# Will this change to a Trainium2 kernel pass its check?

The kernel runs 3 model parts in a row (dcn, ernie, nllbd) on the 8 cores of one Trainium2 chip. It is written with Tile and Bass and kept as a source tree under src/, which a build step joins into one file. The check builds it, runs it in the instruction-level simulator with the race detector on, and compares the outputs with a reference. The source before the change passes.

## The change

~~~diff
--- a/src/ernie/plan.py
+++ b/src/ernie/plan.py
@@ -15,11 +15,11 @@
         (
             KEEP,
             ("tab", "dcn", "a_o", [128, 2, 768], BF),
-            ("y_allA", "start", "b_down", [128, 8, 256], BF),
-            ("y_allB", "a_qkv", "b_down", [128, 8, 512], BF),
+            ("y_allA", "start", "a_down", [128, 8, 256], BF),
+            ("y_allB", "a_qkv", "end", [128, 8, 512], BF),
         ),
         (A_WORK, ("turn_rows", "start", "dcn", [128, 2, 6, 64], BF), ("turn_dup", "start", "dcn", [128, 2, 6, 64, 2], BF)),
-        (198 * KB, *((f"rows0_{i}", "a_o", "n_mlp", [128, 1024], BF) for i in range(2))),
+        (198 * KB, *((f"rows0_{i}", "a_o", "end", [128, 1024], BF) for i in range(2))),
         (
             0,
             ("root1B", "end", "end", [64, 8, 1024], BF),
@@ -30,8 +30,8 @@
     return blocks(
         (
             at(0),
-            ("kA", "a_qkv", "n_cross", [128, 256], BF),
-            ("vA", "a_qkv", "n_cross", [128, 2, 128], BF),
+            ("kA", "a_qkv", "n_self", [128, 256], BF),
+            ("vA", "a_qkv", "n_self", [128, 2, 128], BF),
             ("qA", "a_qkv", "a_attn", [128, 2, 256], BF),
             ("x0A", "a_qkv", "a_o", [128, 8, 32], BF),
             ("x1A", "a_o", "a_down", [128, 8, 32], F32),
@@ -74,7 +74,7 @@
     at = lambda kb: B_WORK + int(kb * KB)
     return blocks(
         (at(0), ("sq_yB", "a_o", "a_o", [128, 8, 512], BF)),
-        (at(0), ("shareB", "n_cross", "b_down", [128, 8, 8, 64], BF)),
+        (at(0), ("shareB", "n_self", "n_mlp", [128, 8, 8, 64], BF)),
         (
             at(8),
             ("rstdB", "a_o", "a_mlp", [128, 512], F32),
@@ -82,31 +82,31 @@
             *((f"rawB{i}", "a_o", "a_mlp", [128, 512], BF) for i in range(3)),
             ("prodB", "a_o", "a_mlp", [128, 2, 512], BF),
         ),
-        (at(8), ("partsB", "n_cross", "end", [128, 8, 512], BF)),
+        (at(8), ("partsB", "n_self", "end", [128, 8, 512], BF)),
         (
             at(21),
-            ("qB", "a_o", "n_cross", [128, 2, 512], BF),
-            ("kB", "a_o", "n_cross", [128, 512], BF),
+            ("qB", "a_qkv", "n_self", [128, 2, 512], BF),
+            ("kB", "a_qkv", "n_self", [128, 512], BF),
             ("vTB", "a_o", "a_mlp", [128, 512], BF),
-            ("vB", "a_mlp", "n_cross", [128, 4, 128], BF),
-            ("x0B", "a_o", "b_o", [128, 8, 64], BF),
-            *((f"{n}B{i}", "a_down", "n_cross", [128, 768], BF) for n in ("p", "pT") for i in range(2)),
-            *((f"statB{i}", "a_down", "n_cross", [128, 2], F32) for i in range(2)),
-            ("mixB", "a_down", "n_mlp", [128, 2, 512], BF),
+            ("vB", "a_qkv", "n_self", [128, 4, 128], BF),
+            ("x0B", "a_o", "n_cross", [128, 8, 64], BF),
+            *((f"{n}B{i}", "a_mlp", "n_self", [128, 768], BF) for n in ("p", "pT") for i in range(2)),
+            *((f"statB{i}", "a_mlp", "n_self", [128, 2], F32) for i in range(2)),
+            ("mixB", "a_mlp", "n_self", [128, 2, 512], BF),
         ),
         (
             at(36),
-            ("h2_allB", "n_mlp", "b_mlp", [128, 8, 512], BF),
-            ("x1B", "n_mlp", "end", [128, 8, 64], F32),
-            ("sqB", "n_mlp", "b_o", [128, 8, 64], BF),
-            ("rB", "n_mlp", "b_o", [128, 64], F32),
+            ("h2_allB", "n_cross", "n_mlp", [128, 8, 512], BF),
+            ("x1B", "n_cross", "end", [128, 8, 64], F32),
+            ("sqB", "n_cross", "n_cross", [128, 8, 64], BF),
+            ("rB", "n_cross", "n_cross", [128, 64], F32),
         ),
         (
             at(21),
-            ("h2B", "n_mlp", "b_o", [128, 8, 64], BF),
+            ("h2B", "n_cross", "n_cross", [128, 8, 64], BF),
         ),
-        (at(27), *((f"{n}B{i}", "b_mlp", "b_mlp", [128, 512], F32) for n in ("th", "g") for i in range(2))),
-        (at(22), ("hidB", "b_mlp", "b_down", [128, 3, 512], BF)),
+        (at(27), *((f"{n}B{i}", "n_mlp", "n_mlp", [128, 512], F32) for n in ("th", "g") for i in range(2))),
+        (at(22), ("hidB", "n_cross", "n_mlp", [128, 3, 512], BF)),
         (at(16), ("y1B", "end", "end", [128, 8, 64], BF), ("rows1B", "end", "end", [64, 1024], BF)),
     )
 def plan():
--- a/src/nllbd/plan.py
+++ b/src/nllbd/plan.py
@@ -13,9 +13,9 @@
         ),
         (
             190 * KB,
-            ("mem_rows", "a_qkv", "n_self", [128, 3, 1024], BF),
+            ("mem_rows", "a_qkv", "n_cross", [128, 3, 1024], BF),
         ),
-        (64 * KB, ("memT", "n_self", "n_cross", [128, 8, 384], BF)),
+        (64 * KB, ("memT", "n_cross", "n_cross", [128, 8, 384], BF)),
         (
             196 * KB,
             ("n_ck", "n_cross", "n_cross", [128, 384], BF),
--- a/src/schedule.py
+++ b/src/schedule.py
@@ -58,14 +58,14 @@
         output.rows_of_e(k, k.bank(4))
         send([k["rowsE"][:, :]])
     k.at("a_o")
-    beside("rA0 rA1 fg rA2 rA3")
+    beside("rA0 rA1 fg")
     with exchange.gather(k, k["h2_allA"][:, :, :], "a0") as send:
         tokens.out_residual(k, A, k.bank(0))
         beside("p0 scales")
         tokens.out_norm(k, A, k.bank(1))
         send(flat(k["h2A"]))
     k.at("a_mlp")
-    beside("p1 p2 p3 turns")
+    beside("p1 p2 p3 turns rA2")
     with exchange.swap(k, k["partsA"][:, :, :], "a1") as send:
         for m in range(3):
             both = k.bank(m)
@@ -75,48 +75,52 @@
         share.all_of(k, A, "hid W_down A", "w_down", k["hidA"], (3, 0, 1, 2))
         send(heads(k["shareA"]))
     k.at("a_down")
-    beside("v fq s0 s1 s2")
+    beside("v fq s0 s1 s2 s3 rA3")
     with exchange.gather(k, k["x3_all"][:, :, :], "a0") as send:
         tokens.down_residual(k, A, k.bank(0))
         send(flat(k["odd"]))
-    beside("s3 s4 s5")
+    beside("s4 s5 s6 s7")
     return root0
 def nllbd(k, beside, root0):
     mixed, b_v = k["n_mix_all"][:, :, :], k["n_bias"][:, V : V + 1]
     k.at("n_self")
     state.start(k)
     state.centred(k, "xn0", 0, gathered=True)
+    beside("s8")
     attend.own(k, (0, 1, 3))
     state.add_bias(k, "xn0", "nllbd_b_o")
     with exchange.gather(k, mixed, "a1") as send:
-        attend.attend(k, "self", k["n_k"], [k["n_v"][:, :]], 96, b_v, (0, 1), True, lambda: beside("s6"))
+        attend.attend(k, "self", k["n_k"], [k["n_v"][:, :]], 96, b_v, (0, 1), True, lambda: beside("s9"))
         send(k["n_mix"][:, :])
-    beside("s7 s8 m1")
+    beside("o0 o1 o2 o3 o4 send_o")
     state.project(k, "xn0", "xn1", "n_o", (0, 1))
     state.centred(k, "xn1", 0)
     k.at("n_cross")
-    beside("m2 fc rB0")
+    beside("x1 h2 send_h2 m1 m2 fc")
     attend.cross_query(k, (3, 1))
     state.add_bias(k, "xn1", "nllbd_b_co")
     values = [k["n_cv"][:, i, :] for i in range(3)]
     with exchange.gather(k, mixed, "a0") as send:
-        attend.attend(k, "cross", k["n_ck"], values, 384, k.column["nllbd_b_cv"], (0, 1), False, lambda: beside("s9"))
+        attend.attend(k, "cross", k["n_ck"], values, 384, k.column["nllbd_b_cv"], (0, 1), False, lambda: beside("rB0"))
         send(k["n_mix"][:, :])
-    beside("fu o0 o1 o2 o3 o4 send_o rB1")
+    beside("g0 u0 g1 fu")
     state.project(k, "xn1", "xn0", "n_co", (0, 1))
     k.at("n_mlp")
+    beside("a0 u1")
     state.centred(k, "xn0", 0)
+    beside("g2 a1")
     with exchange.swap(k, k["n_parts"][:, :, :], "a1") as send:
         nllbd_mlp.up(k, (0, 3, 1))
         state.add_bias(k, "xn0", "nllbd_b_down")
-        beside("x1 rB2")
+        beside("u2")
         nllbd_mlp.share(k, "xn0", (0, 1))
         send(k["n_part"][:, :, :])
-    beside("h2 send_h2 rB3")
+    beside("a2 d0 d1 d2 d3 d4 send_d")
     root = k["root2"][:, :, :]
     with exchange.gather(k, root, "a0") as send:
         nllbd_mlp.finish(k, (0, 1))
         send(k["y2rows"][:, :])
+    beside("rB1 rB2")
     nllbd_mlp.order(k)
     k.sp.dma_start(k.outs[2][:, :], k["y2out"][:, :])
     k.at("b_o")
@@ -124,14 +128,11 @@
     with exchange.to_root(k, [root1[:, :, :]], "r1a") as send:
         tokens.rows(k, A, k.bank(1))
         send([k["rows1A"][:, :]])
-    k.at("b_mlp")
-    beside("g0 u0 g1 a0 u1 g2 a1 u2 a2")
-    k.at("b_down")
-    beside("d0 d1 d2 d3 d4 send_d")
-    k.at("end")
+    beside("rB3")
     for _ in exchange.on_root(k):
         output.store_e(k, root0)
         k.sp.dma_start(k.outs[1][0:256, :].rearrange("(r t) f -> r t f", r=8), root1[:, :, :])
+    k.at("end")
 def vectors(k):
     with k.section("turn v1", "side", ["ident"]) as s:
         s.wait(k.pe, columns.turn(k, s, "v1", k.bank(3)))
~~~

## Review

The change moves side sections, lifetimes in two plan files and the order of beside calls in src/schedule.py. This read is to find out the old order of beside calls and which stage marks k.at sets in src/schedule.py.

~~~text
$ cat -n src/schedule.py | sed -n '1,80p'
1	from src.common import columns, consts, exchange
2	from src.common.arena import BF, Arena
3	from src.common.kernel import Kernel
4	from src.common.stream import Stream
5	from src.common.views import flat, heads, own_tokens
6	from src.dcn import layers, load, output
7	from src.dcn import plan as dcn_plan
8	from src.dcn.config import COLUMNS
9	from src.ernie import attend_a, mlp, project, share, tables, tokens, wave_b, weights
10	from src.ernie import plan as ernie_plan
11	from src.ernie.config import A
12	from src.nllbd import attend, memory, state
13	from src.nllbd import mlp as nllbd_mlp
14	from src.nllbd import plan as nllbd_plan
15	from src.nllbd import weights as nllbd_weights
16	from src.nllbd.config import OWN, SHARED, V
17	STAGES = "start dcn a_qkv a_attn a_e a_o a_mlp a_down n_self n_cross n_mlp b_o b_mlp b_down end".split()
18	TOTAL = 207 * 1024
19	TABLES = "natural_log_exp_and_others"
20	NLLB_CHUNKS = {"n_c": ("cq", "ck", "cv"), "n_qkv": ("q", "k", "v")}
21	def open_kernel(tc, ins, outs):
22	    constants, end = consts.plan(203 * 1024, 158 * 1024, "start", "end")
23	    tables = []
24	    for name, wide, rows_at, turned in (("v0", 4, 162, "dcn"), ("v1", 4, 140, "a_down"), ("v2", 1, 141, "a_down")):
25	        table, end = columns.plan(end, name, wide, rows_at * 1024, turned)
26	        tables.append(table)
27	    return Kernel(tc, ins, outs, Arena(tc, [dcn_plan.plan(), ernie_plan.plan(), nllbd_plan.plan(), constants, *tables], STAGES, TOTAL))
28	def stream_on(k, stream):
29	    chunks = lambda *names: [nllbd_weights.loads(k, name, NLLB_CHUNKS.get(name)) for name in names]
30	    stream.issue("ernie", weights.others(k), 2)
31	    with k.section("fetch v1") as s:
32	        columns.fetch(k, s, "v1", SHARED, k.sp)
33	        columns.fetch(k, s, "v2", OWN, k.sp)
34	    memory.fetch(k, k.sp)
35	    stream.issue("nllbd", chunks("n_c", "n_qkv", "n_o", "n_co", "n_up", "n_down"), 1)
36	def between(k, stream, sums):
37	    k.at("a_qkv")
38	    weights.fold(k, ["w_k", "w_v"], "ernie_g_a")
39	    own_tokens(k, stream.rank, A)
40	    stream_on(k, stream)
41	    with exchange.gather(k, k["y_allB"][:, :, :], "b") as send:
42	        project.scales(k, A, k.bank(3))
43	        output.join_rest(k, sums)
44	        project.wave_a(k, A)
45	        project.values(k, A, k.bank(0))
46	        k.at("a_attn")
47	        attend_a.weights(k, A)
48	        output.add_rest(k, (4, 5))
49	        send(flat(k["yB"]))
50	def ernie(k, stream, beside):
51	    with exchange.swap(k, k["partsA"][:, :, :], "a1") as send:
52	        attend_a.mix(k, A)
53	        share.all_of(k, A, "mix W_o A", "w_o", k["mixA"], (0, 1, 2, 3))
54	        send(heads(k["shareA"]))
55	    k.at("a_e")
56	    root0 = k.nc.dram_tensor("root0", [8, 64, 512], BF)
57	    with exchange.to_root(k, [root0[:, :, :]], "r0") as send:
58	        output.rows_of_e(k, k.bank(4))
59	        send([k["rowsE"][:, :]])
60	    k.at("a_o")
61	    beside("rA0 rA1 fg rA2 rA3")
62	    with exchange.gather(k, k["h2_allA"][:, :, :], "a0") as send:
63	        tokens.out_residual(k, A, k.bank(0))
64	        beside("p0 scales")
65	        tokens.out_norm(k, A, k.bank(1))
66	        send(flat(k["h2A"]))
67	    k.at("a_mlp")
68	    beside("p1 p2 p3 turns")
69	    with exchange.swap(k, k["partsA"][:, :, :], "a1") as send:
70	        for m in range(3):
71	            both = k.bank(m)
72	            mlp.products(k, A, m, both[:, :256], both[:, 256:])
73	            mlp.activate(k, A, m, both[:, :256], both[:, 256:])
74	        k.act.preload_act_table_set(TABLES)
75	        share.all_of(k, A, "hid W_down A", "w_down", k["hidA"], (3, 0, 1, 2))
76	        send(heads(k["shareA"]))
77	    k.at("a_down")
78	    beside("v fq s0 s1 s2")
79	    with exchange.gather(k, k["x3_all"][:, :, :], "a0") as send:
80	        tokens.down_residual(k, A, k.bank(0))
~~~

The two plan files carry lifetimes as pairs of stage names, and how they become memory is not known. This read is to find out how src/common/arena.py places tiles, and what it does when lifetimes at the same offset overlap.

~~~text
$ cat -n src/common/arena.py | sed -n '1,60p'
1	from math import prod
2	from concourse import mybir
3	BF, F32 = mybir.dt.bfloat16, mybir.dt.float32
4	KB = 1024
5	SIZE = {BF: 2, F32: 4}
6	class Arena:
7	    def __init__(self, tc, plans, stages, total):
8	        self.nc, self.stage = tc.nc, {s: i for i, s in enumerate(stages)}
9	        self.base = -(-self.nc.sbuf_base // 32) * 32
10	        self.guard = self.nc.sbuf_tensor("arena", [128, total], mybir.dt.uint8)
11	        self.guard.__enter__()
12	        self.plan, self.placed, self.total = {}, {}, total
13	        for plan in plans:
14	            for name, entry in plan.items():
15	                assert name not in self.plan, name
16	                self.plan[name] = entry
17	        self.check()
18	        self.banks, self.now = {}, 0
19	    def at(self, stage):
20	        assert self.stage[stage] >= self.now, stage
21	        self.now = self.stage[stage]
22	    def span(self, name):
23	        first, last, offset, shape, dtype = self.plan[name]
24	        return self.stage[first], self.stage[last], offset, offset + prod(shape[1:]) * SIZE[dtype]
25	    def check(self):
26	        spans = sorted(((self.span(n), n) for n in self.plan), key=lambda x: x[0][2])
27	        for i, ((a0, a1, lo, hi), name) in enumerate(spans):
28	            assert lo % 32 == 0 and hi <= self.total, (name, lo, hi)
29	            for (b0, b1, low, _), other in spans[i + 1 :]:
30	                if low >= hi:
31	                    break
32	                assert a1 < b0 or b1 < a0, f"{name} and {other} share bytes from {low} in stages {max(a0, b0)}..{min(a1, b1)}"
33	    def __getitem__(self, name):
34	        first, last = self.span(name)[:2]
35	        assert first <= self.now <= last, f"{name} is used in stage {list(self.stage)[self.now]}"
36	        if name not in self.placed:
37	            _, _, offset, shape, dtype = self.plan[name]
38	            self.placed[name] = self.nc.alloc_sbuf_tensor_at(name, shape, dtype, offset=self.base + offset)
39	        return self.placed[name]
40	    def pair(self, i):
41	        if not self.banks:
42	            for name in (0, 1, 2, 3, 4, 6):
43	                self.banks[name] = self.nc.alloc_psum_tensor(f"bank{name}", [128, 512 if name < 4 else 1024], F32)
44	        return self.banks[i][:, :]
45	    def bank(self, i):
46	        at = 512 * (i % 2)
47	        return self.pair(i) if i < 4 else self.pair(i - i % 2)[:, at : at + 512]
48	    def close(self):
49	        self.guard.__exit__(None, None, None)
50	def follow(offset, *entries):
51	    plan = {}
52	    for name, first, last, shape, dtype in entries:
53	        plan[name] = (first, last, offset, shape, dtype)
54	        offset += -(-prod(shape[1:]) * SIZE[dtype] // 32) * 32
55	    return plan, offset
56	def blocks(*all_blocks):
57	    plan = {}
58	    for offset, *entries in all_blocks:
59	        plan |= follow(offset, *entries)[0]
60	    return plan
~~~

The change edits the lifetimes in src/ernie/plan.py, whose offsets and neighbours are not yet seen. This read is to find out the base offsets such as KEEP, A_WORK and B_WORK and every tile that lies in those areas.

~~~text
$ cat -n src/ernie/plan.py | sed -n '1,80p'
1	from src.common.arena import BF, F32, KB, blocks
2	W, B_WORK, A_WORK, KEEP = 64 * KB, 94 * KB, 142 * KB, 175 * KB
3	def weights():
4	    return blocks(
5	        (
6	            W,
7	            ("w_q", "dcn", "a_mlp", [128, 8, 256], BF),
8	            ("w_k", "dcn", "a_mlp", [128, 8, 128], BF),
9	            ("w_v", "dcn", "a_mlp", [128, 8, 128], BF),
10	            ("w_o", "a_qkv", "n_mlp", [128, 2, 1024], BF),
11	            ("w_gate", "a_qkv", "b_mlp", [128, 8, 384], BF),
12	            ("w_up", "a_qkv", "b_mlp", [128, 8, 384], BF),
13	            ("w_down", "a_qkv", "b_down", [128, 3, 1024], BF),
14	        ),
15	        (
16	            KEEP,
17	            ("tab", "dcn", "a_o", [128, 2, 768], BF),
18	            ("y_allA", "start", "b_down", [128, 8, 256], BF),
19	            ("y_allB", "a_qkv", "b_down", [128, 8, 512], BF),
20	        ),
21	        (A_WORK, ("turn_rows", "start", "dcn", [128, 2, 6, 64], BF), ("turn_dup", "start", "dcn", [128, 2, 6, 64, 2], BF)),
22	        (198 * KB, *((f"rows0_{i}", "a_o", "n_mlp", [128, 1024], BF) for i in range(2))),
23	        (
24	            0,
25	            ("root1B", "end", "end", [64, 8, 1024], BF),
26	        ),
27	    )
28	def wave_a():
29	    at = lambda kb: A_WORK + int(kb * KB)
30	    return blocks(
31	        (
32	            at(0),
33	            ("kA", "a_qkv", "n_cross", [128, 256], BF),
34	            ("vA", "a_qkv", "n_cross", [128, 2, 128], BF),
35	            ("qA", "a_qkv", "a_attn", [128, 2, 256], BF),
36	            ("x0A", "a_qkv", "a_o", [128, 8, 32], BF),
37	            ("x1A", "a_o", "a_down", [128, 8, 32], F32),
38	            ("partsA", "a_attn", "a_down", [128, 8, 256], BF),
39	            ("h2_allA", "a_o", "a_mlp", [128, 8, 256], BF),
40	        ),
41	        (
42	            at(12),
43	            ("sq_yA", "a_qkv", "a_qkv", [128, 8, 256], BF),
44	            ("rstdA", "a_qkv", "a_qkv", [128, 256], F32),
45	            ("csA", "a_qkv", "a_qkv", [128, 2, 256], BF),
46	            ("rawA", "a_qkv", "a_qkv", [128, 3, 256], BF),
47	            ("vTA", "a_qkv", "a_qkv", [128, 256], BF),
48	            ("prodA", "a_qkv", "a_qkv", [128, 6, 256], BF),
49	        ),
50	        (
51	            at(12),
52	            ("pA", "a_attn", "a_attn", [128, 768], BF),
53	            ("pTA", "a_attn", "a_attn", [128, 768], BF),
54	            ("statA", "a_attn", "a_attn", [128, 2, 4], F32),
55	            ("mixA", "a_attn", "a_attn", [128, 2, 256], BF),
56	        ),
57	        (
58	            at(17),
59	            ("shareA", "a_attn", "a_mlp", [128, 8, 8, 32], BF),
60	            ("sqA", "a_o", "a_o", [128, 8, 32], BF),
61	            ("rA", "a_o", "a_o", [128, 32], F32),
62	            ("h2A", "a_o", "a_o", [128, 8, 32], BF),
63	            *((f"{n}A{i}", "a_mlp", "a_mlp", [128, 256], F32) for n in ("th", "g") for i in range(2)),
64	            ("hidA", "a_mlp", "a_mlp", [128, 3, 256], BF),
65	        ),
66	        (
67	            at(30),
68	            ("y1A", "a_down", "b_o", [128, 8, 32], BF),
69	            ("odd", "a_down", "a_down", [128, 8, 16], BF),
70	            ("rows1A", "a_down", "b_o", [32, 1024], BF),
71	        ),
72	    )
73	def wave_b():
74	    at = lambda kb: B_WORK + int(kb * KB)
75	    return blocks(
76	        (at(0), ("sq_yB", "a_o", "a_o", [128, 8, 512], BF)),
77	        (at(0), ("shareB", "n_cross", "b_down", [128, 8, 8, 64], BF)),
78	        (
79	            at(8),
80	            ("rstdB", "a_o", "a_mlp", [128, 512], F32),
~~~

Arena.check refuses overlapping stages for tiles that share bytes, and Arena.__getitem__ asserts the stage of each use. Open hazards: a use outside its lifetime; overlapping byte ranges in one stage; reused bytes or banks without a wait. What do the remaining lines of src/ernie/plan.py place near B_WORK?

~~~text
$ cat -n src/ernie/plan.py | sed -n '73,113p'
73	def wave_b():
74	    at = lambda kb: B_WORK + int(kb * KB)
75	    return blocks(
76	        (at(0), ("sq_yB", "a_o", "a_o", [128, 8, 512], BF)),
77	        (at(0), ("shareB", "n_cross", "b_down", [128, 8, 8, 64], BF)),
78	        (
79	            at(8),
80	            ("rstdB", "a_o", "a_mlp", [128, 512], F32),
81	            ("csB", "a_o", "a_mlp", [128, 2, 512], BF),
82	            *((f"rawB{i}", "a_o", "a_mlp", [128, 512], BF) for i in range(3)),
83	            ("prodB", "a_o", "a_mlp", [128, 2, 512], BF),
84	        ),
85	        (at(8), ("partsB", "n_cross", "end", [128, 8, 512], BF)),
86	        (
87	            at(21),
88	            ("qB", "a_o", "n_cross", [128, 2, 512], BF),
89	            ("kB", "a_o", "n_cross", [128, 512], BF),
90	            ("vTB", "a_o", "a_mlp", [128, 512], BF),
91	            ("vB", "a_mlp", "n_cross", [128, 4, 128], BF),
92	            ("x0B", "a_o", "b_o", [128, 8, 64], BF),
93	            *((f"{n}B{i}", "a_down", "n_cross", [128, 768], BF) for n in ("p", "pT") for i in range(2)),
94	            *((f"statB{i}", "a_down", "n_cross", [128, 2], F32) for i in range(2)),
95	            ("mixB", "a_down", "n_mlp", [128, 2, 512], BF),
96	        ),
97	        (
98	            at(36),
99	            ("h2_allB", "n_mlp", "b_mlp", [128, 8, 512], BF),
100	            ("x1B", "n_mlp", "end", [128, 8, 64], F32),
101	            ("sqB", "n_mlp", "b_o", [128, 8, 64], BF),
102	            ("rB", "n_mlp", "b_o", [128, 64], F32),
103	        ),
104	        (
105	            at(21),
106	            ("h2B", "n_mlp", "b_o", [128, 8, 64], BF),
107	        ),
108	        (at(27), *((f"{n}B{i}", "b_mlp", "b_mlp", [128, 512], F32) for n in ("th", "g") for i in range(2))),
109	        (at(22), ("hidB", "b_mlp", "b_down", [128, 3, 512], BF)),
110	        (at(16), ("y1B", "end", "end", [128, 8, 64], BF), ("rows1B", "end", "end", [64, 1024], BF)),
111	    )
112	def plan():
113	    return weights() | wave_a() | wave_b()
~~~

Whether the exchange objects named a0, a1, b, r0 and r1a share counters or buffers is not yet shown. This read is to find out which semaphores src/common/exchange.py increments and waits on, and what gather, swap, to_root and on_root do in which order.

~~~text
$ cat -n src/common/exchange.py | sed -n '1,60p'
1	from contextlib import contextmanager
2	from concourse import mybir
3	from concourse.replica_groups import CoreAddress, get_dma_mask_from_physical, logical_to_physical_core_id
4	from concourse.tile import Entry
5	GROUP = [list(range(8))]
6	ARMS = 128
7	POOL, SP = mybir.EngineType.Pool, mybir.EngineType.SP
8	def rank_of(arm):
9	    return arm.logical % 8
10	def route(arm, rank):
11	    here = arm.pa.phys
12	    there = logical_to_physical_core_id(arm.logical - rank_of(arm) + rank)
13	    to, mask = CoreAddress.from_physical(there), get_dma_mask_from_physical(here, there)
14	    return dict(pid=to.pnc, routing_id=to.rid, dma_engine_mask=mask), bin(mask).count("1")
15	def entry(hearers):
16	    table = {}
17	    for core in range(ARMS):
18	        here, chip = logical_to_physical_core_id(core), core - core % 8
19	        row = []
20	        for rank in hearers(core % 8):
21	            there = logical_to_physical_core_id(chip + rank)
22	            mask = get_dma_mask_from_physical(here, there)
23	            row.append((there, (mask & -mask).bit_length() - 1))
24	        table[here] = tuple(row)
25	    return Entry(first=tuple(table[here] for here in range(ARMS)))
26	@contextmanager
27	def opened(k, dst, stream, send, entry=None):
28	    outs = dst if isinstance(dst, list) else [dst]
29	    with k.tc.collective(entry=entry, replica_groups=GROUP, shared_outs=outs, sems=1, stream=stream) as cc:
30	        yield lambda src: send(cc, dst, src)
31	def pair(k, dst, stream="pair"):
32	    def send(cc, dst, src):
33	        (arrived,) = cc.sems
34	        for arm in k.tc.SwitchCoreId([POOL], n=ARMS):
35	            to, engines = route(arm, rank_of(arm) ^ 1)
36	            cc.remote_dma(dst, src, remote_sem=arrived, **to)
37	        cc.wait_inc(arrived, engines, acquire=[dst])
38	    return opened(k, dst, stream, send, entry(lambda rank: [rank ^ 1]))
39	def broadcast(cc, dst, src, **pattern):
40	    (arrived,) = cc.sems
41	    cc.wait_inc(arrived, cc.remote_dma_broadcast_einops(dst, src, remote_sem=arrived, **pattern), acquire=[dst])
42	def gather(k, dst, stream):
43	    return opened(k, dst, stream, lambda cc, dst, src: broadcast(cc, dst, src, repeat="R p f -> S p R f"))
44	def swap(k, dst, stream):
45	    return opened(k, dst, stream, lambda cc, dst, src: broadcast(cc, dst, src, rearrange="R p S f -> S p R f"))
46	def to_root(k, dsts, stream, slot=lambda dst, r: dst[r]):
47	    def send(cc, dsts, sources):
48	        (arrived,) = cc.sems
49	        for arm in k.tc.SwitchCoreId([POOL], n=ARMS):
50	            to, _ = route(arm, 0)
51	            for dst, src in zip(dsts, sources):
52	                cc.remote_dma(slot(dst, rank_of(arm)), src, remote_sem=arrived, **to)
53	            if rank_of(arm) == 0:
54	                total = len(dsts) * sum(bin(get_dma_mask_from_physical(logical_to_physical_core_id(arm.logical + r), arm.pa.phys)).count("1") for r in range(8))
55	                cc.wait_inc(arrived, total, acquire=dsts)
56	    return opened(k, dsts, stream, send, entry(lambda rank: range(1, 8) if rank == 0 else []))
57	def on_root(k):
58	    for arm in k.tc.SwitchCoreId([SP], n=ARMS):
59	        if rank_of(arm) == 0:
60	            yield arm
~~~

Collectives pass a stream and one semaphore. The side sections named in beside are p, rA, rB, s, o, g, u, a, d and others, and their code is not seen. This read is to find out how src/ernie/wave_b.py builds them and which banks and tiles each one names.

~~~text
$ cat -n src/ernie/wave_b.py | sed -n '1,56p'
1	from src.common import exchange
2	from src.common.views import flat, heads, own_tokens
3	from src.dcn import output
4	from src.ernie import attend_b, mlp, project, share, tokens
5	from src.ernie.config import A, B
6	def projections(k, rank):
7	    def scales():
8	        own_tokens(k, rank, B)
9	        project.scales(k, B, k.bank(3))
10	    def chunk(c):
11	        if c < 4:
12	            project.chunk_product(k, B, c, k.bank(4 + c))
13	        if 0 < c < 4:
14	            project.chunk_swap(k, B, c - 1, k.bank(3 + c))
15	        if c > 1:
16	            project.chunk_turn(k, B, c - 2, k.bank(2 + c))
17	    def last():
18	        project.chunk_turn(k, B, 3, k.bank(7))
19	        chunk(4)
20	        project.values(k, B, k.bank(3))
21	    return {"scales": scales, "turns": last} | {f"p{c}": lambda c=c: chunk(c) for c in range(4)}
22	def attention(k):
23	    return {f"s{n}": lambda n=n: attend_b.piece(k, B, n) for n in range(attend_b.PIECES)}
24	def shared(k, prefix, name, weight, act):
25	    banks = lambda i: (4, 5) if i % 2 == 0 else (6, 7)
26	    def product(i):
27	        if i < 4:
28	            share.products(k, B, name, weight, k[act], (2 * i, 2 * i + 1), banks(i))
29	        if i:
30	            share.evacuate(k, B, (2 * i - 2, 2 * i - 1), banks(i - 1))
31	    def send():
32	        with exchange.swap(k, k["partsB"][:, :, :], "b") as send:
33	            send(heads(k["shareB"]))
34	    return {f"{prefix}{i}": lambda i=i: product(i) for i in range(5)} | {f"send {prefix}": send}
35	def residual(k):
36	    def send():
37	        with exchange.gather(k, k["h2_allB"][:, :, :], "b") as send:
38	            send(flat(k["h2B"]))
39	    return {"x1": lambda: tokens.out_residual(k, B, k.bank(2)), "h2": lambda: tokens.out_norm(k, B, k.bank(2)), "send h2": send}
40	def feed_forward(k):
41	    banks = lambda m: (k.bank(4), k.bank(5)) if m % 2 == 0 else (k.bank(6), k.bank(7))
42	    pieces = {}
43	    for m in range(3):
44	        pieces[f"g{m}"] = lambda m=m: mlp.products(k, B, m, banks(m)[0], None)
45	        pieces[f"u{m}"] = lambda m=m: mlp.products(k, B, m, None, banks(m)[1])
46	        pieces[f"a{m}"] = lambda m=m: mlp.activate(k, B, m, *banks(m))
47	    return pieces
48	def rows_of_y0(k):
49	    one = lambda wave, pair: lambda: output.rows_of(k, wave, pair, k.bank(3), pair % 2, "side")
50	    return {f"r{wave.name}{pair}": one(wave, pair) for wave in (A, B) for pair in range(4)}
51	def last(k):
52	    tokens.down_residual(k, B, k.bank(2))
53	    tokens.rows(k, B, k.bank(2))
54	def pieces(k, rank):
55	    out = projections(k, rank) | attention(k) | shared(k, "o", "mix W_o B", "w_o", "mixB") | residual(k)
56	    return out | rows_of_y0(k) | feed_forward(k) | shared(k, "d", "hid W_down B", "w_down", "hidB") | {"y1": lambda: last(k)}
~~~

The pieces s0 to s9 call attend_b.piece, and the change runs s3 in a_down and s8 before attend.own. This read is to find out which tiles and banks src/ernie/attend_b.py uses in each piece, and how many pieces there are.

~~~text
$ cat -n src/ernie/attend_b.py | sed -n '1,60p'
1	from src.common import softmax
2	from src.common.arena import BF
3	STEPS = [(h, i) for h in range(2) for i in range(2, 6)]
4	PIECES = len(STEPS) + 2
5	def scores(k, w, s, n):
6	    nc = k.nc
7	    h, i = STEPS[n]
8	    keys, bank = (i + 1) * 128, k.arena.pair(4 if n % 2 == 0 else 6)
9	    q, first = k["qB"][:, h, (i - 2) * 128 : (i - 1) * 128], min(keys, 512)
10	    nc.tensor.matmul(bank[:, :256], lhsT=q, rhs=k["kA"][:, :], start=True, stop=False)
11	    nc.tensor.matmul(bank[:, 256:first], lhsT=q, rhs=k["kB"][:, : first - 256], start=False, stop=keys > 512)
12	    if keys > 512:
13	        nc.tensor.matmul(bank[:, 512:keys], lhsT=q, rhs=k["kB"][:, 256 : keys - 256], start=True, stop=False)
14	    mark = s.PE.mark(nc.tensor.matmul(bank[:, keys - 128 : keys], lhsT=k["ident"][:, :], rhs=k["causal"][:, :], start=False, stop=True))
15	    s.done(mark, k["qB"], k["kA"], k["kB"])
16	    return bank, keys, mark
17	def mix(k, w, s, n):
18	    h, i = STEPS[n]
19	    for j in range(i + 1):
20	        value = k["vA"][:, j, :] if j < 2 else k["vB"][:, j - 2, :]
21	        mm = k.nc.tensor.matmul(k.bank(2)[:, (i - 2) * 128 : (i - 1) * 128], lhsT=value, rhs=k[f"pTB{n % 2}"][:, j * 128 : j * 128 + 128], start=j == 0, stop=j == i)
22	    mark = s.PE.mark(mm)
23	    s.done(mark, k[f"pTB{n % 2}"], k["vA"], k["vB"], k.bank(2))
24	    return h, i, mark
25	def piece(k, w, n):
26	    nc, reads = k.nc, ["ident"] + ["causal"] * (n < 8)
27	    with k.section(f"attend B{n}", w.chain, reads if n < 9 else []) as s:
28	        if n < 8:
29	            bank, keys, scored = scores(k, w, s, n)
30	        if 0 < n < 9:
31	            last = n - 1
32	            blocks, p, pT, total = STEPS[last][1] + 1, k[f"pB{last % 2}"], k[f"pTB{last % 2}"], k[f"statB{last % 2}"][:, 1:2]
33	            inverse = softmax.inverse(k, s, total)
34	            s.wait(k.dve, inverse)
35	            weighed = softmax.weigh(k, s, p[:, : blocks * 128], total)
36	            s.wait(k.pe, weighed)
37	            turned = k.bank(3).bitcast(BF)
38	            for j in range(blocks):
39	                t = nc.tensor.transpose(turned[:, j * 128 : j * 128 + 128], p[:, j * 128 : j * 128 + 128], k["ident"][:, :])
40	            ready = s.PE.mark(t)
41	            s.done(ready, p)
42	            s.done(weighed, k[f"statB{last % 2}"])
43	        if n > 1:
44	            h, i, mixed = mix(k, w, s, n - 2)
45	        if n < 8:
46	            p, stat = k[f"pB{n % 2}"], k[f"statB{n % 2}"]
47	            s.wait(k.dve, scored)
48	            found = softmax.peak(k, s, bank[:, :keys], stat[:, 0:1])
49	        if 0 < n < 9:
50	            engine, line, copy = (k.act, s.ACT, nc.scalar.copy) if n % 2 else (k.dve, s.DVE, nc.vector.tensor_copy)
51	            s.wait(engine, ready)
52	            copied = line.mark(copy(pT[:, : blocks * 128], turned[:, : blocks * 128]))
53	            s.done(copied, k.bank(3), pT)
54	        if n < 8:
55	            s.wait(k.act, found)
56	            summed = softmax.exps(k, s, bank[:, :keys], p[:, :keys], stat[:, 0:1], stat[:, 1:2])
57	            s.done(summed, bank, p, stat)
58	        if n > 1 and i == 5:
59	            s.wait(k.act, mixed)
60	            s.done(s.ACT.mark(nc.scalar.copy(k["mixB"][:, h, :], k.bank(2))), k["mixB"], k.bank(2))
~~~

The piece functions x1, h2 and y1 lead to src/ernie/tokens.py, which also serves wave A. This read is to find out which tiles and banks out_residual, out_norm, down_residual and rows use, against the changed lifetimes of x0B, h2B, sqB and rB.

~~~text
$ cat -n src/ernie/tokens.py | sed -n '1,52p'
1	from concourse import mybir
2	from src.common import norm
3	from src.common.arena import BF
4	from src.dcn.output import by_feature, in_order
5	ADD, MUL = mybir.AluOpType.add, mybir.AluOpType.mult
6	F = mybir.ActivationFunctionType
7	def sum_parts(k, w, s, bank):
8	    for r in range(8):
9	        mm = k.nc.tensor.matmul(bank[:, : 8 * w.own], lhsT=k["ident"][:, :], rhs=k["parts" + w.name][:, r, :], start=r == 0, stop=r == 7)
10	    ready = s.PE.mark(mm)
11	    s.done(ready, k["parts" + w.name])
12	    s.wait(k.dve, ready)
13	    return bank[:, : 8 * w.own].rearrange("p (c t) -> p c t", c=8)
14	def out_residual(k, w, bank):
15	    nc, x0, x1, sq = k.nc, k["x0" + w.name], k["x1" + w.name], k["sq" + w.name]
16	    with k.section(f"x1 {w.name}", w.chain, ["ident"]) as s:
17	        wide = sum_parts(k, w, s, bank)
18	        added = s.DVE.mark(nc.vector.tensor_tensor(x1[:, :, :], wide, x0[:, :, :], ADD))
19	        s.wait(k.act, added)
20	        squared = s.ACT.mark(nc.scalar.activation(sq[:, :, :], x1[:, :, :], F.Square))
21	        s.done(added, bank, x0)
22	        s.done(squared, sq, x1)
23	def out_norm(k, w, stat):
24	    nc, n, x1, sq, h2, r = k.nc, w.own, k["x1" + w.name], k["sq" + w.name], k["h2" + w.name], k["r" + w.name]
25	    with k.section(f"h2 {w.name}", w.chain, ["mean1024", "eps6"]) as s:
26	        summed = norm.mean(k, s, stat[:, :n], lambda c: sq[:, c, :])
27	        ln, exp = norm.rsqrt(k, s, r[:, :], stat[:, :n], "eps6", summed)
28	        s.wait(k.dve, exp)
29	        scaled = s.DVE.mark(nc.vector.tensor_tensor(h2[:, :, :], x1[:, :, :], norm.widen(r[:, :], 8), MUL))
30	        s.done(summed, sq)
31	        s.done(ln, stat)
32	        s.done(scaled, x1, h2, r)
33	def down_residual(k, w, bank):
34	    nc, x1, y1 = k.nc, k["x1" + w.name], k["y1" + w.name]
35	    with k.section(f"y1 {w.name}", w.chain, ["ident"]) as s:
36	        wide = sum_parts(k, w, s, bank)
37	        if w.name == "A":
38	            odd = s.DVE.mark(nc.vector.tensor_tensor(k["odd"][:, :, :], wide[:, :, 1::2], x1[:, :, 1::2], ADD))
39	            s.done(odd, k["odd"])
40	        added = s.DVE.mark(nc.vector.tensor_tensor(y1[:, :, :], wide, x1[:, :, :], ADD))
41	        s.done(added, bank, x1, y1)
42	def rows(k, w, bank):
43	    nc, n, y1, out = k.nc, w.own, k["y1" + w.name], k["rows1" + w.name]
44	    with k.section(f"y1 rows {w.name}", w.chain, ["ident"]) as s:
45	        turned = bank.bitcast(BF)
46	        for c in range(8):
47	            t = nc.tensor.transpose(turned[:n, c * 128 : c * 128 + 128], y1[:, c, :], k["ident"][:, :])
48	        ready = s.PE.mark(t)
49	        s.wait(k.act, ready)
50	        copied = s.ACT.mark(nc.scalar.copy(by_feature(out[:, :]), in_order(turned[:n, :])))
51	        s.done(ready, y1)
52	        s.done(copied, bank, out)
~~~

The o and d pieces lead to share.products and share.evacuate. This read is to find out which accesses and done marks src/ernie/share.py gives shareB and banks 4 to 7.

~~~text
$ cat -n src/ernie/share.py | sed -n '1,47p'
1	from src.common.layout import chunk_columns
2	def products(k, w, name, weight, act, chunks, banks):
3	    T, n = w.tokens, 512 // w.tokens
4	    with k.section(name, w.chain) as s:
5	        for i, c in enumerate(chunks):
6	            out = k.bank(banks[i // n])[:, i % n * T : i % n * T + T]
7	            for kk in range(act.shape[1]):
8	                mm = k.nc.tensor.matmul(out, lhsT=k[weight][:, kk, chunk_columns(c)], rhs=act[:, kk, :], start=kk == 0, stop=kk == act.shape[1] - 1)
9	            if i % n == n - 1:
10	                ready = s.PE.mark(mm)
11	                s.done(ready, out)
12	        s.done(ready, k[weight], act)
13	def evacuate(k, w, chunks, banks):
14	    share, T, n = k["share" + w.name], w.tokens, 512 // w.tokens
15	    with k.section(f"share {w.name}{chunks[0]}", w.chain) as s:
16	        for i in range(0, len(chunks), n):
17	            bank, c = k.bank(banks[i // n]), chunks[i]
18	            out = share[:, :, c : c + n, :].rearrange("p r c t -> p c r t")
19	            source = bank[:, :].rearrange("p (c r t) -> p c r t", c=n, r=8)
20	            if i // n % 2:
21	                done = s.ACT.mark(k.nc.scalar.copy(out, source))
22	            else:
23	                done = s.DVE.mark(k.nc.vector.tensor_copy(out, source))
24	            s.done(done, bank, share)
25	def all_of(k, w, name, weight, act, banks):
26	    share, T = k["share" + w.name], w.tokens
27	    last, read = {}, {}
28	    with k.section(name, w.chain) as s:
29	        for b in range(4):
30	            bank = k.bank(banks[b])
31	            if banks[b] in read:
32	                s.wait(k.pe, read[banks[b]])
33	            for j in range(2):
34	                c = 2 * b + j
35	                for kk in range(act.shape[1]):
36	                    mm = k.nc.tensor.matmul(bank[:, j * T : j * T + T], lhsT=k[weight][:, kk, chunk_columns(c)], rhs=act[:, kk, :], start=kk == 0, stop=kk == act.shape[1] - 1)
37	            ready = s.PE.mark(mm)
38	            engine, line, copy = (k.act, s.ACT, k.nc.scalar.copy) if b % 2 else (k.dve, s.DVE, k.nc.vector.tensor_copy)
39	            s.wait(engine, ready)
40	            out = share[:, :, 2 * b : 2 * b + 2, :].rearrange("p r c t -> p c r t")
41	            done = line.mark(copy(out, bank.rearrange("p (c r t) -> p c r t", c=2, r=8)))
42	            read[banks[b]] = last[line.name] = done
43	        for mark in last.values():
44	            s.done(mark, share)
45	        for b, mark in read.items():
46	            s.done(mark, k.bank(b))
47	        s.done(ready, k[weight], act)
~~~

The g, u and a pieces lead to src/ernie/mlp.py; g and u pass None for one of the two banks, a passes both. This read is to find out the sections, waits and done marks of products and activate, now that nllbd sections run between them.

~~~text
$ cat -n src/ernie/mlp.py | sed -n '1,23p'
1	from concourse import mybir
2	ADD, MUL = mybir.AluOpType.add, mybir.AluOpType.mult
3	TANH = mybir.ActivationFunctionType.Tanh
4	def product(k, w, name, m, bank):
5	    act = k["h2_all" + w.name][:, :, :].rearrange("p r (c t) -> p r c t", c=8)
6	    out = bank.rearrange("p (r t) -> p r t", r=8)
7	    for kk in range(8):
8	        mm = k.nc.tensor.matmul(out, lhsT=k[name][:, kk, m * 128 : m * 128 + 128], rhs=act[:, :, kk, :], start=kk == 0, stop=kk == 7)
9	    return mm
10	def products(k, w, m, gate, up):
11	    with k.section(f"gate and up {w.name}{m}", w.chain) as s:
12	        for name, bank in (("w_gate", gate), ("w_up", up)):
13	            if bank is not None:
14	                s.done(s.PE.mark(product(k, w, name, m, bank)), k[name], k["h2_all" + w.name], bank)
15	def activate(k, w, m, gate, up):
16	    nc, hid, th, g = k.nc, k["hid" + w.name], k[f"th{w.name}{m % 2}"], k[f"g{w.name}{m % 2}"]
17	    with k.section(f"silu {w.name}{m}", w.chain) as s:
18	        turned = s.ACT.mark(nc.scalar.activation(th[:, :], gate, TANH, scale=0.5))
19	        s.wait(k.dve, turned)
20	        gated = s.DVE.mark(nc.vector.scalar_tensor_tensor(g[:, :], th[:, :], 1.0, gate, ADD, MUL))
21	        s.wait(k.dve, gated)
22	        done = s.DVE.mark(nc.vector.scalar_tensor_tensor(hid[:, m, :], g[:, :], 0.5, up, MUL, MUL))
23	        s.done(done, hid, th, g, gate, up)
~~~

Lines read list banks and tiles with done marks; bank 2 holds wave B's mix from s2 to s9. The change lets qB, kB and vB begin at a_qkv, at 115, 117 and 119 KB, and Arena.check refuses shared bytes in overlapping stages. This read is to find out which tiles src/dcn/plan.py keeps in the 94 KB to 142 KB area until a_qkv or later.

~~~text
$ cat -n src/dcn/plan.py | sed -n '1,28p'
1	from src.common.arena import BF, F32, KB, blocks
2	WEIGHTS, WORK, ROWS = 0, 94 * KB, 198 * KB
3	STATE, HALF = [128, 4, 256], [128, 2, 256]
4	def plan():
5	    each = lambda names, shape, dtype=BF, last="dcn": [(name, "dcn", last, shape, dtype) for name in names]
6	    both = lambda *names: [f"{name}_{who}" for name in names for who in ("own", "oth")]
7	    weight = lambda n, *names: each([f"w_{name}" for name in names], [128, n, 512])
8	    return blocks(
9	        (WEIGHTS, *weight(8, "c0", "d1a", "c1", "c2", "d1b", "d3"), *weight(16, "d2")),
10	        (
11	            WORK,
12	            *each(both("x0", "h1a", "h1b"), STATE),
13	            *each(both("h2a", "h2b"), HALF),
14	            *each(both("statA"), [128, 2, 64], F32),
15	            *each(both("statR"), [128, 2, 192], F32, "a_attn"),
16	            *each(["xb1", "xb2", "xb3", "xo1", "xo2", "sq"], STATE),
17	            *each(["xf0", "xf1", "tmp"], STATE, F32, "a_attn"),
18	            *each(["rstd0"], [128, 256], F32, "a_attn"),
19	            *each(["bias_sum", "half_g"], [128, 4], F32, "a_attn"),
20	        ),
21	        (150 * KB, *each(["xrows0", "xrows1"], [128, 1024])),
22	        (
23	            ROWS,
24	            *each(["yE", "yA"], [128, 4, 64], last="a_e"),
25	            *each(["yB"], [128, 4, 128], last="a_attn"),
26	            ("rowsE", "a_e", "a_e", [64, 512], BF),
27	        ),
28	    )
~~~

dcn/plan.py keeps a_attn tiles at 111 to 114 KB and from 126 KB, clear of qB, kB and vB. Do state functions touch bank 2 or banks 4 to 7?

~~~text
$ cat -n src/nllbd/state.py | sed -n '1,49p'
1	from concourse import mybir
2	from src.common import norm
3	from src.common.layout import chunk_columns
4	from src.nllbd.config import EPS, N
5	ADD = mybir.AluOpType.add
6	def start(k):
7	    nc, x3 = k.nc, k["x3_all"]
8	    with k.section("x3") as s:
9	        source = x3[:, 0:6, :].rearrange("p r (c t) -> p c r t", c=8)
10	        out = k["xn0"][:, :, :].rearrange("p c (r t) -> p c r t", r=6)
11	        s.done(s.DVE.mark(nc.vector.tensor_copy(out, source)), k["xn0"], x3)
12	def centred(k, x, bank, gathered=False):
13	    x3 = k["x3_all"]
14	    act = (lambda c: x3[:, 0:6, c * 16 : c * 16 + 16]) if gathered else (lambda c: k["n_xb"][:, c, :])
15	    mean = k.bank(bank)[:, :N]
16	    with k.section("ln centre", reads=["mean1024"]) as s:
17	        ready, squared = norm.centre(k, s, k[x], act, k["n_cent"], k["n_sq"], mean)
18	        s.done(ready[1], k[x], mean, x3 if gathered else k["n_xb"], k["n_cent"])
19	        s.done(squared[1], k["n_sq"], k["n_cent"])
20	def scale(k, s, bank):
21	    var = k.bank(bank)[:, :N]
22	    summed = norm.mean(k, s, var, lambda c: k["n_sq"][:, c, :])
23	    ln, exp = norm.rsqrt(k, s, k["n_r"][:, :], var, EPS, summed)
24	    s.done(summed, k["n_sq"])
25	    s.done(ln, k.bank(bank))
26	    s.done(exp, k["n_r"])
27	    return exp
28	def add_bias(k, x, bias):
29	    nc, t, b = k.nc, k[x], k.column[bias]
30	    with k.section(f"add {bias}", reads=["v1_cols"]) as s:
31	        s.done(s.DVE.mark(nc.vector.tensor_tensor(t[:, :, :], t[:, :, :], b[:, :].unsqueeze(2).broadcast_to([128, 8, N]), ADD)), t)
32	def project(k, x, new, w, banks):
33	    nc, mix, old, out, xb = k.nc, k["n_mix_all"], k[x], k[new], k["n_xb"]
34	    with k.section(f"project {w}") as s:
35	        for half in range(2):
36	            bank = k.bank(banks[half])
37	            for j in range(4):
38	                c = 4 * half + j
39	                for kk in range(8):
40	                    mm = nc.tensor.matmul(bank[:, j * N : j * N + N], lhsT=k[w][:, kk, chunk_columns(c)], rhs=mix[:, kk, :], start=kk == 0, stop=kk == 7)
41	            ready = s.PE.mark(mm)
42	            cs = slice(4 * half, 4 * half + 4)
43	            s.wait(k.dve, ready)
44	            added = s.DVE.mark(nc.vector.tensor_tensor(out[:, cs, :], bank[:, : 4 * N].rearrange("p (c t) -> p c t", c=4), old[:, cs, :], ADD))
45	            s.wait(k.act, added)
46	            copied = s.ACT.mark(nc.scalar.copy(xb[:, cs, :], out[:, cs, :]))
47	            s.done(added, bank, out, old)
48	        s.done(ready, k[w], mix)
49	        s.done(copied, xb, out)
~~~

state.py takes banks passed in, namely 0 or 1 at the printed calls, so neither bank 2 nor 4 to 7. Stream b entry code was not read and stays open. Does the changed kernel pass the check?

## Verdict

1. The change runs the wave B pieces s, o, x1, h2, g, u, a and d earlier, memory pieces later, and moves lifetimes to match.
2. Bytes: Arena.check compares stages. The early qB, kB and vB lie at 115 to 120 KB; dcn tiles kept to a_attn lie at 111 to 114 KB and from 126 KB. In n_cross hidB (116 to 119), x0B (120 to 121) and h2B (115 to 116) are apart; thB and gB (121 to 129) begin in n_mlp, when mixB has ended. The moved uses that were read fall in their stages. Closed.
3. Reused bytes: the moved s, o, x1, h2, g, u, a and d sections list their tiles in done.
4. Banks: wave B's mix holds bank 2 from s2 to s9; the nllbd calls between take 0, 1 and 3, and rA3 takes 3. x1 follows s9, which lists bank 2. Bank 4 is refilled by g2 after a0 lists it. Closed.
5. Stream b keeps the order o, h2, d, each wait_inc following its send, with no second b collective inside. Each core traces one order, so a cross-core cycle is unlikely. The handshake code was not read: this weighs most, and likely holds.
6. Data order: x1 before send d. Likely passes.

Forecast: passes.

## The check

~~~text
tile_stack_dcn_ernie_nllbd.py: 41 modules, 1952 lines
Relative error of output 0 in the simulator: 2.633e-03
Relative error of output 1 in the simulator: 4.375e-03
Relative error of output 2 in the simulator: 5.531e-03
1 passed
~~~

## What the pass rests on

The check passed, with relative error 4.375e-03 on output 1, so the forecast held; that does not show why. In the changed order g0 fills bank 4 before the n_co projection and a0 reads it after. Is that projection's choice of banks 0 and 1 what keeps the gate intact?

The change leaves the gate product of g0 in bank 4 while state.project for n_co runs, and a0 reads it afterwards. Banks 0 and 1 at that call keep the projection off it. Before the change g0 ran after the projection, so bank 4 had no gate product to lose. With bank 4 as first bank, the projection is still ordered after g0 and before a0, yet it writes four blocks of N columns over the gate. a0 then likely takes projection sums as gate values, so wave B rows of output 1 go wrong, without a race.

~~~diff
--- a/src/schedule.py
+++ b/src/schedule.py
@@ -104,7 +104,7 @@
         attend.attend(k, "cross", k["n_ck"], values, 384, k.column["nllbd_b_cv"], (0, 1), False, lambda: beside("rB0"))
         send(k["n_mix"][:, :])
     beside("g0 u0 g1 fu")
-    state.project(k, "xn1", "xn0", "n_co", (0, 1))
+    state.project(k, "xn1", "xn0", "n_co", (4, 1))
     k.at("n_mlp")
     beside("a0 u1")
     state.centred(k, "xn0", 0)
~~~

Wrong values: the build should succeed, the race detector should stay silent, output 1 likely exceeds the tolerance, and outputs 0 and 2 likely keep relative errors 2.633e-03 and 5.531e-03.

~~~text
tile_stack_dcn_ernie_nllbd.py: 41 modules, 1952 lines
Relative error of output 0 in the simulator: 2.633e-03
Relative error of output 1 in the simulator: 1.327e-01
Relative error of output 2 in the simulator: 5.531e-03
E   AssertionError: relative error 1.326934e-01 > 2e-2 in output 1
E   assert 0.1326933699839957 < 0.02
1 failed
~~~

## Why

In src/schedule.py the changed order runs g0, u0, g1 and fu, then the n_co projection, then a0. By src/ernie/wave_b.py, g0 puts its gate product in bank 4 and a0 reads it there; with banks 0 and 1 the projection leaves it alone. With the projection's first bank set to 4, the error of output 1 rose from 4.375e-03 to 1.327e-01, above the limit of 2e-2, while outputs 0 and 2 kept their errors and no race was reported. That run isolates this bank choice alone; the moved lifetimes and the order on stream b were not tested by a break.

In the source before the change no projection stood between g0 and a0; in the version that passed, the one between them used banks 0 and 1; in the version that failed, it wrote bank 4.

Read before the verdict: src/schedule.py:1-80, src/common/arena.py:1-60, src/ernie/plan.py:1-80, src/ernie/plan.py:73-113, src/common/exchange.py:1-60, src/ernie/wave_b.py:1-56, src/ernie/attend_b.py:1-60, src/ernie/tokens.py:1-52, src/ernie/share.py:1-47, src/ernie/mlp.py:1-23, src/dcn/plan.py:1-28, src/nllbd/state.py:1-49.
